# Will this change to a Trainium2 kernel pass its check?

The kernel runs 4 model parts in a row (aimv2, gmlpb, mamba370, rnnt) on the 8 cores of one Trainium2 chip. It is written with Tile and Bass and kept as a source tree under src/, which a build step joins into one file. The check builds it, runs it in the instruction-level simulator with the race detector on, and compares the outputs with a reference. The source before the change passes.

## The change

~~~diff
--- a/src/aimv2/config.py
+++ b/src/aimv2/config.py
@@ -1,12 +1,11 @@
 from src.common.tokens import A, B, C
 T, D, DK = 1280, 1024, 8
 HEADS, E = 8, 128
-HID, HT, TP = 2816, 22, 352
+HID, HT, TP = 2816, 11, 352
 SCALE = 0.088388348
 CHUNKS = [(0, 512), (512, 512), (1024, 256)]
 TILES = T // 128
 PARTS = {"ab": (A + B, range(0, 6)), "c": (C, range(6, 10))}
 TP_TILES = [(0, 128), (128, 128), (256, 96)]
-GROUP = 2
-LOADS = [(0, 4), (4, 4), (8, 4), (12, 4), (16, 4), (20, 2)]
+LOADS = [(0, 4), (4, 4), (8, 3)]
 
--- a/src/aimv2/mlp.py
+++ b/src/aimv2/mlp.py
@@ -1,7 +1,10 @@
-from src.aimv2.config import DK, GROUP, HT, LOADS
+from concourse import bass
+from src.aimv2.config import DK, HT, LOADS
 from src.common.env import ACT, ALU
+from src.common.sends import swap
 from src.common.tables import EXP_TANH, LOG_EXP, use
 N = 96
+COLS = 128 * HT
 def silu_times(env, out, tmp, gate, up):
     nc = env.nc
     nc.scalar.activation(out=tmp, in_=gate, func=ACT.Tanh, scale=0.5)
@@ -11,46 +14,53 @@
     def __init__(self, env):
         self.env, self.w, self.down = env, [], {}
     def load_up(self, first, last):
-        env = self.env
-        src = [env.ins[f"aimv2_w_{n}"].rearrange("(k p) h -> p k h", p=128) for n in ("gate", "up")]
+        env, at = self.env, (self.env.pid % 2) * COLS
+        src = [env.ins[f"aimv2_w_{n}"] for n in ("gate", "up")]
         for i in range(first, last):
             m0, n = LOADS[i]
             w = env.tile(f"w_gu{i}")
             for j in range(2):
-                env.stream.load(w[:, j], src[j][:, :, 128 * m0 : 128 * (m0 + n)])
+                env.stream.load(w[:, j], src[j][:, bass.ds(at + 128 * m0, 128 * n)].rearrange("(k p) h -> p k h", p=128))
             self.w += [(w, m) for m in range(n)]
     def load_down(self, half):
-        w = self.down[half] = self.env.tile(f"w_dn{half}")
-        src = self.env.ins["aimv2_w_down"].rearrange("(h p) d -> p h d", p=128)
-        for h0 in range(0, HT, 11):
-            self.env.stream.load(w[:, h0 : h0 + 11, :], src[:, h0 : h0 + 11, 512 * half : 512 * half + 512])
+        w, at = self.env.tile(f"w_dn{half}"), (self.env.pid % 2) * COLS
+        src = self.env.ins["aimv2_w_down"][bass.ds(at, COLS), 512 * half : 512 * half + 512]
+        self.env.stream.load(w[:], src.rearrange("(h p) d -> p h d", p=128))
+        self.down[half] = w
     def run(self, h2, x2):
-        env, nc, banks = self.env, self.env.nc, self.env.banks([0, 1, 2])
+        env, nc, banks = self.env, self.env.nc, self.env.banks([0, 1])
         self.hid, self.y0T, self.x2 = env.tile("hid_ab"), env.tile("y0T_ab"), x2
         use(env, EXP_TANH)
-        for m0 in range(0, HT, GROUP):
-            ps = banks.tile([128, 2, GROUP, N])
+        for m, (w, i) in enumerate(self.w):
+            ps = banks.tile([128, 2, 2, N])
             for j in range(2):
-                for i in range(GROUP):
-                    w, m = self.w[m0 + i]
-                    for k in range(DK):
-                        nc.tensor.matmul(ps[:, j, i, :], w[:, j, k, 128 * m : 128 * m + 128], h2[:, k, :], start=k == 0, stop=k == DK - 1)
-            env.background("c", 0 if m0 == 0 else 2 if m0 + GROUP == HT else 1)
+                for k in range(DK):
+                    nc.tensor.matmul(ps[:, j], w[:, j, k, 128 * i : 128 * i + 128], h2[:, :, k, :], start=k == 0, stop=k == DK - 1)
+            env.background("c", 0 if m == 0 else 2 if m + 1 == HT else 1)
             env.background("g", 1)
-            silu_times(env, self.hid[:, m0 : m0 + GROUP, :], env.tile("act_ab")[:], ps[:, 0], ps[:, 1])
+            silu_times(env, self.hid[:, m], env.tile("act_ab")[:], ps[:, 0], ps[:, 1])
         use(env, LOG_EXP)
         env.background.finish("g")
-        for _ in self.project(0, 3):
+        for _ in self.project(0, (2, 3)):
             pass
         return self.y0T
-    def project(self, half, bank):
-        nc, acc = self.env.nc, self.env.bank(bank, [128, 4, N])
+    def project(self, half, banks):
+        env, nc = self.env, self.env.nc
+        accs = [env.bank(b, [128, 2, 2, N]) for b in banks]
         for m in range(HT):
             for d in range(4):
-                nc.tensor.matmul(acc[:, d, :], self.down[half][:, m, 128 * d : 128 * d + 128], self.hid[:, m, :], start=m == 0 and d == 0, stop=m == HT - 1 and d == 3)
+                nc.tensor.matmul(accs[d // 2][:, d % 2], self.down[half][:, m, 128 * d : 128 * d + 128], self.hid[:, m], start=m == 0 and d % 2 == 0, stop=m == HT - 1 and d % 2 == 1)
             if m == HT // 2:
                 yield
-        cut = slice(4 * half, 4 * half + 4)
-        nc.vector.tensor_tensor(out=self.y0T[:, cut], in0=acc[:], in1=self.x2[:, cut], op=ALU.add)
+        mine, theirs, got = (env.tile(f"{n}{half}") for n in ("part_own", "part_peer", "part_got"))
+        for j, acc in enumerate(accs):
+            cut = slice(2 * j, 2 * j + 2)
+            (nc.scalar.copy if j else nc.vector.tensor_copy)(out=theirs[:, cut], in_=acc[:, :, 1])
+        swap(env, got[:], theirs[:], half > 0)
+        for j, acc in enumerate(accs):
+            cut, at = slice(2 * j, 2 * j + 2), 4 * half + 2 * j
+            nc.vector.tensor_tensor(out=mine[:, cut], in0=acc[:, :, 0], in1=self.x2[:, at : at + 2], op=ALU.add)
+        yield
+        self.last = nc.vector.tensor_tensor(out=self.y0T[:, 4 * half : 4 * half + 4], in0=mine[:], in1=got[:], op=ALU.add)
         yield
 
--- a/src/aimv2/oproj.py
+++ b/src/aimv2/oproj.py
@@ -19,8 +19,9 @@
     for d in range(DK):
         nc.tensor.matmul(total[:], env.consts.ones[:], sq[:, d, :], start=d == 0, stop=d == DK - 1)
     rsqrt(env, rs[:], total[:], 1.0 / D)
+    own = h2[:, 0] if part == "ab" else h2[:]
     for j in range(2):
         cut = slice(half * j, half * j + half)
-        nc.vector.tensor_tensor(out=h2[:, cut], in0=xg[:, cut], in1=rs[:].unsqueeze(1).to_broadcast([128, half, n]), op=ALU.mult)
+        nc.vector.tensor_tensor(out=own[:, cut], in0=xg[:, cut], in1=rs[:].unsqueeze(1).to_broadcast([128, half, n]), op=ALU.mult)
     return x2, h2, first
 
--- a/src/aimv2/plan.py
+++ b/src/aimv2/plan.py
@@ -11,17 +11,17 @@
         "x_rs": Buf([128, 2], F32, "start", "a_norm", 4),
         "hT": Buf([128, DK, T], BF16, "a_norm", "a_att"),
         "w_qkv": Buf([128, 3, DK, E], BF16, "start", "a_att"),
-        "qT": Buf([128, T], BF16, "a_qkv", "g_in"),
-        "kT": Buf([128, T], BF16, "a_qkv", "g_in"),
-        "v": Buf([128, TILES, E], BF16, "a_qkv", "g_in"),
-        "att_p": Buf([128, T], BF16, "a_att", "g_in", 2),
-        "att_pt": Buf([128, TILES, 128], BF16, "a_att", "g_in", 2),
-        "att_s": Buf([128, 4], F32, "a_att", "g_in", 4),
-        "att_o": Buf([128, E], BF16, "a_att", "g_in", 2),
+        "qT": Buf([128, T], BF16, "a_qkv", "a_mlp"),
+        "kT": Buf([128, T], BF16, "a_qkv", "a_mlp"),
+        "v": Buf([128, TILES, E], BF16, "a_qkv", "a_mlp"),
+        "att_p": Buf([128, T], BF16, "a_att", "a_mlp", 2),
+        "att_pt": Buf([128, TILES, 128], BF16, "a_att", "a_mlp", 2),
+        "att_s": Buf([128, 4], F32, "a_att", "a_mlp", 4),
+        "att_o": Buf([128, E], BF16, "a_att", "a_mlp", 2),
         "w_o": Buf([128, HEADS, 1024], BF16, "a_norm", "g_spat"),
         "w_dn0": Buf([128, HT, 512], BF16, "a_qkv", "a_mlp"),
         "w_dn1": Buf([128, HT, 512], BF16, "m_out", "end"),
-        "hid_ab": Buf([128, HT, 96], BF16, "a_mlp", "end"),
+        "hid_ab": Buf([128, HT, 2, 96], BF16, "a_mlp", "end"),
         "act_ab": Buf([128, 2, 96], F32, "a_mlp", "a_mlp", 3),
         "w_guC": Buf([128, 2, DK, 352], BF16, "g_in", "r_mlp"),
         "w_dnC": Buf([128, 3, 1024], BF16, "g_in", "end"),
@@ -33,7 +33,7 @@
     }
     for i, (_, n) in enumerate(LOADS):
         b[f"w_gu{i}"] = Buf([128, 2, DK, 128 * n], BF16, "a_norm", "a_mlp")
-    for part, att, o, up, end in (("ab", "a_att", "a_oproj", "a_mlp", "end"), ("c", "a_att", "g_in", "m_in", "end")):
+    for part, att, o, up, end in (("ab", "a_att", "a_oproj", "a_mlp", "end"), ("c", "a_att", "a_mlp", "m_in", "end")):
         n = PARTS[part][0]
         b |= {
             f"x_own_{part}": Buf([n, 1024], BF16, "a_norm", "a_att"),
@@ -44,10 +44,14 @@
             f"xg_{part}": Buf([128, DK, n], BF16, o, up),
             f"sq_{part}": Buf([128, DK, n], BF16, o, up),
             f"rs_{part}": Buf([128, n], F32, o, up),
-            f"h2_{part}": Buf([128, DK, n], BF16, o, up),
+            f"h2_{part}": Buf([128, 2, DK, n] if part == "ab" else [128, DK, n], BF16, "start" if part == "ab" else o, up),
             f"y0T_{part}": Buf([128, DK, n], BF16, "a_mlp" if part == "ab" else "r_rec", end),
         }
         for half in range(2):
+            if part == "ab":
+                born, dies = ("a_mlp", "g_in") if half == 0 else ("m_out", "end")
+                b |= {f"part_own{half}": Buf([128, 4, 96], F32, born, dies), f"part_peer{half}": Buf([128, 4, 96], F32, born, dies)}
+                b[f"part_got{half}"] = Buf([128, 4, 96], F32, "start" if half == 0 else born, dies)
             b[f"y0_{part}{half}"] = Buf([n, 512], BF16, "g_in" if part == "ab" else "r_in", "end")
-    return b | vectors.bufs("aimv2", 8, "start", "a_att", "g_in")
+    return b | vectors.bufs("aimv2", 8, "start", "a_att", "a_mlp")
 
--- a/src/aimv2/stages.py
+++ b/src/aimv2/stages.py
@@ -7,12 +7,13 @@
 from src.aimv2.oproj import oproj
 from src.aimv2.qkv import Qkv
 from src.common.exchange import exchange
+from src.common.sends import swap
 from src.common.vectors import Vectors
 class Aimv2:
     def __init__(self, env):
         self.env, ins = env, env.ins
         self.vec = Vectors(env, "aimv2", [("g_m", ins["aimv2_g_m"], 128)])
-        self.qkv, self.mlp = Qkv(env), Mlp(env)
+        self.qkv, self.mlp, self.tp = Qkv(env), Mlp(env), MlpTp(env)
     def attend(self, load_pos):
         env, qkv = self.env, self.qkv
         norm = NormIn(env, qkv)
@@ -24,13 +25,13 @@
         env.load_pid()
         own = {"ab": own_x(env, "ab")}
         self.vec.load()
-        self.mlp.load_up(0, 1)
+        self.mlp.load_up(0, 2)
         self.w_o, self.got, self.mix = env.tile("w_o"), env.tile("got_ab"), {p: env.tile(f"mix_{p}") for p in PARTS}
         env.stream.load(self.w_o[:], env.ins["aimv2_w_o"].rearrange("(k p) d -> p k d", p=128))
         own["c"] = own_x(env, "c")
-        self.mlp.load_up(1, 4)
         load_pos()
-        self.mlp.load_up(4, 5)
+        self.mlp.load_up(2, 3)
+        self.mlp.load_down(0)
         self.xT = {}
         norm.run(lambda: self.xT.update(ab=own_xT(env, "ab", own["ab"], 0)))
         for n in pipelined(env, qkv, [(self.mix["ab"], i) for i in range(6)] + [(self.mix["c"], i) for i in (6, 7)]):
@@ -42,6 +43,7 @@
         env = self.env
         self.x2, self.h2, first = oproj(env, "ab", self.w_o, self.got, self.xT["ab"], self.vec, [0, 1], 2)
         env.stream.hold(first)
+        swap(env, self.h2[:, 1], self.h2[:, 0])
         env.background.add("c", in_background(env, self.qkv, self.mix["c"], (8, 9)))
         env.background.add("c", self.rest_of_c())
     def feed_forward(self):
@@ -54,14 +56,13 @@
         env = self.env
         send(env, "ab", env.y0_rows, 0)
         yield
-        yield from self.mlp.project(1, 7)
+        yield from self.mlp.project(1, (6, 7))
         send(env, "ab", rows(env, "ab", env.y0T, 1, 7), 1)
         yield
     def rest_of_c(self):
         env, got = self.env, self.env.tile("got_c")
         exchange(env, [(got[:], self.mix["c"][:])], True, rearrange="R p S k -> S p R k")
         yield
-        self.tp = MlpTp(env)
         x2, h2, _ = oproj(env, "c", self.w_o, got, self.xT["c"], self.vec, [4, 5], 6)
         yield
         yield from self.tp.run(x2, h2)
--- a/src/common/sends.py
+++ b/src/common/sends.py
@@ -8,6 +8,12 @@
 def route(core):
     peer = get_cc_xor_peer_info(core, core % CORES)
     return peer.peer_pid, peer.peer_routing_id, peer.peer_dma_mask
+def swap(env, dst, src, background=False):
+    with env.tc.collective(replica_groups=GROUP, shared_outs=[dst], sems=1, stream=fresh_stream(env) if background else None) as cc:
+        for arm in env.tc.SwitchCoreId([POOL], n=ARMS):
+            peer = get_cc_xor_peer_info(arm.logical, 1)
+            cc.remote_dma(dst, src, remote_sem=cc.sems[0], pid=peer.peer_pid, routing_id=peer.peer_routing_id, dma_engine_mask=peer.peer_dma_mask)
+        cc.wait_inc(cc.sems[0], get_cc_xor_peer_info(0, 1).peer_dma_mask.bit_count(), acquire=[dst])
 class Outbox:
     def __init__(self, env, index):
         self.env, self.out = env, env.outs[index]
--- a/src/gmlpb/plan.py
+++ b/src/gmlpb/plan.py
@@ -6,11 +6,11 @@
         "g_wp": Buf([128, TILES, T], BF16, "a_norm", "a_oproj"),
         "long_row": Buf([128, HALF], BF16, "start", "r_in"),
         "short_row": Buf([128, T], BF16, "start", "g_out"),
-        "g_w_in": Buf([128, 2, DK, HALF], BF16, "g_in", "g_in"),
+        "g_w_in": Buf([128, 2, DK, HALF], BF16, "a_oproj", "g_in"),
         "g_w_posT": Buf([N, 8, T], BF16, "g_in", "g_spat"),
         "g_wpT": Buf([128, TILES, T], BF16, "a_oproj", "g_in"),
         "g_gain": Buf([N, 2, HALF], BF16, "a_mlp", "g_in"),
-        "g_w_out": Buf([P, CT, D], BF16, "g_in", "g_out"),
+        "g_w_out": Buf([P, CT, D], BF16, "a_oproj", "g_out"),
         "g_ln_c": Buf([128, DK, N], BF16, "g_in", "g_in"),
         "g_ln_sq": Buf([128, DK, N], BF16, "g_in", "g_in"),
         "g_ln_rs": Buf([128, N], F32, "g_in", "g_in"),
--- a/src/schedule.py
+++ b/src/schedule.py
@@ -28,40 +28,39 @@
             aimv2, gmlpb, mamba, rnnt = Aimv2(env), Gmlpb(env), Mamba(env), Rnnt(env)
             aimv2.attend(gmlpb.prm.load_pos)
             aimv2.cross()
-            aimv2.mlp.load_up(5, 6)
             gmlpb.prm.load()
-            aimv2.mlp.load_down(0)
+            gmlpb.prm.load_in()
+            gmlpb.prm.load_out()
             stores = list(gmlpb.prm.turn_pos(range(4), (4, 5, 6, 7)))
             for keep in stores + list(gmlpb.prm.turn_pos((4, 5), (4, 5))):
                 keep()
+            gmlpb.prm.sort_pos()
             gmlpb.prm.vec.turn(6)
             bg.add("g", gmlpb.prm.gains(3))
             aimv2.feed_forward()
-            gmlpb.prm.load_in()
-            gmlpb.prm.load_out()
-            gmlpb.prm.sort_pos()
+            aimv2.tp.load()
             mamba.prm.load()
             gmlpb.norm()
-            aimv2.tp.load()
             warm(env, 4, 0)
             gmlpb.project(aimv2.first_rows)
             bg.add("m", mamba.prm.prepare())
             bg("m", 5)
-            mamba.prm.load_out(0, 6)
             gmlpb.spatial()
             bg("c", 3)
             gmlpb.finish()
-            mamba.prm.load_out(6, 12)
+            mamba.prm.load_out(0, 8)
             bg.finish("m")
             mamba.enter()
-            for _ in mamba.prm.prepare_out(0, 12):
+            for _ in mamba.prm.prepare_out(0, 8):
                 pass
             bg("c", 6)
             mamba.scan()
             gmlpb.emit()
             bg("rest", 1)
-            mamba.prm.load_out(12, 16)
+            mamba.prm.load_out(8, 16)
             rnnt.prm.load()
+            for _ in mamba.prm.prepare_out(8, 12):
+                pass
             for _ in mamba.prm.prepare_out(12, 16):
                 pass
             bg("c", 3)
~~~

## Review

The diff alone is printed so far: it adds a swap collective in src/common/sends.py, halves HT to 11 and moves tile lifetimes. Which files make up src/, so that placement code can be located?

~~~text
$ wc -l src/*
    1 src/NAME
   89 src/aimv2/attention.py
   11 src/aimv2/config.py
   17 src/aimv2/emit.py
   55 src/aimv2/mlp.py
   47 src/aimv2/mlp_tp.py
   77 src/aimv2/norm_in.py
   25 src/aimv2/oproj.py
   52 src/aimv2/plan.py
   51 src/aimv2/qkv.py
   70 src/aimv2/stages.py
  206 src/build.py
   53 src/common/arena.py
   15 src/common/background.py
   30 src/common/consts.py
   22 src/common/env.py
   10 src/common/exchange.py
   24 src/common/norms.py
    7 src/common/rows.py
   35 src/common/sends.py
   14 src/common/shards.py
   12 src/common/stream.py
    6 src/common/tables.py
   15 src/common/tokens.py
   26 src/common/vectors.py
    4 src/common/warm.py
    5 src/gmlpb/config.py
   13 src/gmlpb/out.py
   48 src/gmlpb/params.py
   29 src/gmlpb/plan.py
   34 src/gmlpb/project.py
   13 src/gmlpb/spatial.py
   45 src/gmlpb/stages.py
    6 src/main.py
    9 src/mamba370/config.py
    9 src/mamba370/conv.py
   19 src/mamba370/decay.py
    9 src/mamba370/emit.py
   68 src/mamba370/mix.py
   20 src/mamba370/norm_in.py
   32 src/mamba370/out.py
   70 src/mamba370/params.py
   44 src/mamba370/plan.py
   35 src/mamba370/project.py
   48 src/mamba370/stages.py
    5 src/rnnt/config.py
   19 src/rnnt/drive.py
    9 src/rnnt/emit.py
   34 src/rnnt/mlp.py
   26 src/rnnt/params.py
   25 src/rnnt/plan.py
   34 src/rnnt/recur.py
   13 src/rnnt/stages.py
   83 src/schedule.py
 1778 total
~~~

The list shows 1778 lines, with src/common/arena.py at 53 lines. How does arena.py place tiles by first and last stage?

~~~text
$ cat -n src/common/arena.py | sed -n '1,53p'
1	from dataclasses import dataclass
2	from math import prod
3	from concourse import mybir
4	BF16, F32 = mybir.dt.bfloat16, mybir.dt.float32
5	LIMIT, BANK = 207 * 1024, 2048
6	@dataclass
7	class Buf:
8	    shape: list
9	    dtype: object
10	    born: str
11	    dies: str
12	    slots: int = 1
13	    @property
14	    def bytes(self):
15	        size = prod(self.shape[1:]) * (2 if self.dtype == BF16 else 4)
16	        return (size + 31) // 32 * 32 * self.slots
17	def first_fit(bufs, stages, key):
18	    at, done = {}, []
19	    for name, b in sorted(bufs.items(), key=key):
20	        lo, hi = stages.index(b.born), stages.index(b.dies)
21	        assert lo <= hi, name
22	        off = 0
23	        for o, size, l, h in sorted(done):
24	            if l <= hi and lo <= h and o < off + b.bytes and off < o + size:
25	                off = o + size
26	        at[name] = off
27	        done.append((off, b.bytes, lo, hi))
28	    return max(o + s for o, s, _, _ in done), at
29	def place(bufs, stages):
30	    span = lambda b: stages.index(b.dies) - stages.index(b.born) + 1
31	    keys = [lambda kv: (-kv[1].bytes, kv[0]), lambda kv: (-kv[1].bytes * span(kv[1]), kv[0]), lambda kv: (-span(kv[1]), -kv[1].bytes, kv[0])]
32	    keys += [lambda kv: (kv[1].bytes < 4096, -span(kv[1]), -kv[1].bytes, kv[0]), lambda kv: (kv[1].bytes < 8192, stages.index(kv[1].born), -kv[1].bytes, kv[0])]
33	    top, at = min((first_fit(bufs, stages, k) for k in keys), key=lambda r: r[0])
34	    assert top <= LIMIT, f"SBUF plan needs {top} of {LIMIT} bytes"
35	    return at
36	class Arena:
37	    def __init__(self, env, stages, bufs):
38	        self.bufs, self.at, self.count = bufs, place(bufs, stages), {}
39	        self.sbuf, self.psum = env.pool("arena"), env.psum_pool("banks")
40	    def tile(self, name, shape=None):
41	        b, n = self.bufs[name], self.count.get(name, 0)
42	        self.count[name] = n + 1
43	        off = self.at[name] + b.bytes // b.slots * (n % b.slots)
44	        return self.sbuf.tile(list(shape or b.shape), b.dtype, offset=off, name=f"{name}_{n}")
45	    def bank(self, i, shape, dtype=F32):
46	        n = self.count[i] = self.count.get(i, 0) + 1
47	        return self.psum.tile(list(shape), dtype, offset=BANK * i, name=f"bank{i}_{n}")
48	class Banks:
49	    def __init__(self, arena, banks):
50	        self.arena, self.banks, self.n = arena, list(banks), 0
51	    def tile(self, shape, dtype=F32):
52	        self.n += 1
53	        return self.arena.bank(self.banks[(self.n - 1) % len(self.banks)], shape, dtype)
~~~

The list of files shows src/schedule.py with 83 lines, which the change reorders. In which order do the stages, loads and background pieces stand before the change, and what are the stage names?

~~~text
$ cat -n src/schedule.py | sed -n '1,80p'
1	from concourse import mybir
2	from src.aimv2 import plan as aimv2_plan
3	from src.aimv2.emit import store
4	from src.aimv2.stages import Aimv2
5	from src.common import consts, vectors
6	from src.common.background import Background
7	from src.common.env import Env
8	from src.common.sends import Outbox
9	from src.common.stream import Stream
10	from src.common.warm import warm
11	from src.gmlpb import plan as gmlpb_plan
12	from src.gmlpb.stages import Gmlpb
13	from src.mamba370 import plan as mamba_plan
14	from src.mamba370.stages import Mamba
15	from src.rnnt import plan as rnnt_plan
16	from src.rnnt.stages import Rnnt
17	E = mybir.EngineType
18	STAGES = "start a_norm a_qkv a_att a_oproj a_mlp g_in g_spat g_out m_in m_mix m_out r_in r_rec r_mlp end".split()
19	def run(tc, ins, outs):
20	    bufs = consts.BUFS | aimv2_plan.bufs() | gmlpb_plan.bufs() | mamba_plan.bufs() | rnnt_plan.bufs()
21	    with Env(tc, ins, outs, STAGES, bufs) as env:
22	        env.stream, env.background = Stream(env), Background()
23	        env.outbox = [Outbox(env, i) for i in range(4)]
24	        bg = env.background
25	        with tc.manual_schedule(engines={E.PE, E.Activation, E.DVE, E.SP}):
26	            vectors.clear_rows(env, ("aimv2", "gmlpb", "mamba", "rnnt", "long_row", "short_row", "tiny_row"))
27	            env.consts = consts.Consts(env)
28	            aimv2, gmlpb, mamba, rnnt = Aimv2(env), Gmlpb(env), Mamba(env), Rnnt(env)
29	            aimv2.attend(gmlpb.prm.load_pos)
30	            aimv2.cross()
31	            aimv2.mlp.load_up(5, 6)
32	            gmlpb.prm.load()
33	            aimv2.mlp.load_down(0)
34	            stores = list(gmlpb.prm.turn_pos(range(4), (4, 5, 6, 7)))
35	            for keep in stores + list(gmlpb.prm.turn_pos((4, 5), (4, 5))):
36	                keep()
37	            gmlpb.prm.vec.turn(6)
38	            bg.add("g", gmlpb.prm.gains(3))
39	            aimv2.feed_forward()
40	            gmlpb.prm.load_in()
41	            gmlpb.prm.load_out()
42	            gmlpb.prm.sort_pos()
43	            mamba.prm.load()
44	            gmlpb.norm()
45	            aimv2.tp.load()
46	            warm(env, 4, 0)
47	            gmlpb.project(aimv2.first_rows)
48	            bg.add("m", mamba.prm.prepare())
49	            bg("m", 5)
50	            mamba.prm.load_out(0, 6)
51	            gmlpb.spatial()
52	            bg("c", 3)
53	            gmlpb.finish()
54	            mamba.prm.load_out(6, 12)
55	            bg.finish("m")
56	            mamba.enter()
57	            for _ in mamba.prm.prepare_out(0, 12):
58	                pass
59	            bg("c", 6)
60	            mamba.scan()
61	            gmlpb.emit()
62	            bg("rest", 1)
63	            mamba.prm.load_out(12, 16)
64	            rnnt.prm.load()
65	            for _ in mamba.prm.prepare_out(12, 16):
66	                pass
67	            bg("c", 3)
68	            mamba.finish()
69	            rnnt.prm.fetch("w_o", "w_mup", "w_mdown")
70	            aimv2.mlp.load_down(1)
71	            bg("c", 4)
72	            bg.add("y2", mamba.rest())
73	            rnnt.recur()
74	            store(env, "ab", 0)
75	            env.outbox[1].store([lambda t: t[:, :]])
76	            rnnt.finish()
77	            for name in ("c", "rest"):
78	                bg.finish(name)
79	            env.outbox[2].store([lambda t: t[:, :]])
80	            store(env, "ab", 1)
~~~

Open hazard: sort_pos, load_in and load_out now run ahead of feed_forward. Which tiles does src/gmlpb/params.py take in sort_pos, turn_pos, load_in and load_out?

~~~text
$ cat -n src/gmlpb/params.py | sed -n '1,48p'
1	from src.common.arena import BF16
2	from src.common.rows import broadcast
3	from src.common.tokens import A, B, B0, CORES
4	from src.common.vectors import Vectors
5	from src.gmlpb.config import DK, HALF, N, P, T, TILES
6	class Params:
7	    def __init__(self, env):
8	        self.env, self.ins = env, env.ins
9	    def load_pos(self):
10	        self.wp, self.turned = self.env.tile("g_wp"), self.env.tile("g_wpT")
11	        self.env.stream.load(self.wp[:], self.ins["gmlpb_w_pos0"].rearrange("(s p) t -> p s t", p=128))
12	    def load(self):
13	        env, load, ins = self.env, self.env.stream.load, self.ins
14	        b_in = ins["gmlpb_b_in0"]
15	        self.vec = Vectors(env, "gmlpb", [("g_a", ins["gmlpb_g_a0"], 128), ("b_a", ins["gmlpb_b_a0"], 128), ("b_in", b_in[:HALF], P)])
16	        self.vec.load()
17	        self.rows, self.short = env.rows["long_row"], env.rows["short_row"]
18	        for j, src in enumerate((b_in[HALF:], ins["gmlpb_g_s0"][:], ins["gmlpb_b_s0"][:])):
19	            load(self.rows[32 * j : 32 * j + 1, :], src.unsqueeze(0))
20	        load(self.short[:1, :], ins["gmlpb_b_pos0"].rearrange("s o -> o s"))
21	        load(self.short[32:33, : self.ins["gmlpb_b_out0"].shape[0]], ins["gmlpb_b_out0"][:].unsqueeze(0))
22	    def load_in(self):
23	        self.w_in = self.env.tile("g_w_in")
24	        src = self.ins["gmlpb_w_in0"].rearrange("(k p) c -> p k c", p=128)
25	        for j in (1, 0):
26	            for k in range(0, DK, 2):
27	                self.env.stream.load(self.w_in[:, j, k : k + 2, :], src[:, k : k + 2, HALF * j : HALF * j + HALF])
28	    def load_out(self):
29	        self.w_out = self.env.tile("g_w_out")
30	        self.env.stream.load(self.w_out[:], self.ins["gmlpb_w_out0"].rearrange("(k p) d -> p k d", p=P))
31	    def turn_pos(self, tiles, banks):
32	        env, nc = self.env, self.env.nc
33	        for t, bank in zip(tiles, banks):
34	            ps = env.bank(bank, [128, T], BF16)
35	            for s in range(TILES):
36	                nc.tensor.transpose(out=ps[:, 128 * s : 128 * s + 128], in_=self.wp[:, s, 128 * t : 128 * t + 128], identity=env.consts.ident[:])
37	            yield lambda t=t, ps=ps: (nc.vector.tensor_copy if t % 2 else nc.scalar.copy)(out=self.turned[:, t, :], in_=ps[:])
38	    def sort_pos(self):
39	        self.w_posT = self.env.tile("g_w_posT")
40	        for r in range(CORES):
41	            for at, n, t in ((0, A, A * r), (A, B, B0 + B * r)):
42	                self.env.stream.load(self.w_posT[at : at + n, r, :], self.turned[t % 128 : t % 128 + n, t // 128, :])
43	    def gains(self, bank):
44	        self.gain = self.env.tile("g_gain")
45	        for j in range(2):
46	            for c in range(0, HALF, 512):
47	                broadcast(self.env, self.gain[:, j, c : c + 512], self.rows, slice(c, c + 512), 1 + j, bank)
48	                yield
~~~

schedule.py printed load_in, load_out and sort_pos of gmlpb after feed_forward before the change. Which gmlpb tiles are born and die at which stages in src/gmlpb/plan.py, in particular those that sort_pos could touch ahead of g_in?

~~~text
$ cat -n src/gmlpb/plan.py | sed -n '1,29p'
1	from src.common import vectors
2	from src.common.arena import BF16, F32, Buf
3	from src.gmlpb.config import CT, D, DK, HALF, MY, N, P, T, TILES
4	def bufs():
5	    return vectors.bufs("gmlpb", 24, "a_oproj", "g_in", "g_spat") | {
6	        "g_wp": Buf([128, TILES, T], BF16, "a_norm", "a_oproj"),
7	        "long_row": Buf([128, HALF], BF16, "start", "r_in"),
8	        "short_row": Buf([128, T], BF16, "start", "g_out"),
9	        "g_w_in": Buf([128, 2, DK, HALF], BF16, "g_in", "g_in"),
10	        "g_w_posT": Buf([N, 8, T], BF16, "g_in", "g_spat"),
11	        "g_wpT": Buf([128, TILES, T], BF16, "a_oproj", "g_in"),
12	        "g_gain": Buf([N, 2, HALF], BF16, "a_mlp", "g_in"),
13	        "g_w_out": Buf([P, CT, D], BF16, "g_in", "g_out"),
14	        "g_ln_c": Buf([128, DK, N], BF16, "g_in", "g_in"),
15	        "g_ln_sq": Buf([128, DK, N], BF16, "g_in", "g_in"),
16	        "g_ln_rs": Buf([128, N], F32, "g_in", "g_in"),
17	        "g_h": Buf([128, DK, N], BF16, "g_in", "g_in"),
18	        "g_side": Buf([N, HALF], BF16, "g_in", "g_in"),
19	        "g_st": Buf([N, 3, 6], F32, "g_in", "g_in"),
20	        "g_mv": Buf([N, 2], F32, "g_in", "g_in"),
21	        "g_rs": Buf([N, 1], F32, "g_in", "g_in"),
22	        "g_nrm": Buf([N, HALF], BF16, "g_in", "g_spat"),
23	        "g_side_all": Buf([N, 8, MY], BF16, "a_mlp", "g_spat"),
24	        "g_u": Buf([P, CT, N], BF16, "g_in", "g_out"),
25	        "g_mixed": Buf([P, 2, 8, N], BF16, "g_spat", "g_out"),
26	        "g_got": Buf([P, CT, N], BF16, "a_mlp", "g_out"),
27	        "g_prod": Buf([P, CT, N], BF16, "g_out", "g_out"),
28	        "y1": Buf([N, D], BF16, "g_out", "end"),
29	    }
~~~

gmlpb/plan.py keeps g_w_posT born at g_in while sort_pos runs before the end of a_mlp, so its bytes may lie under a tile ending at a_mlp. sort_pos takes g_w_posT at a fixed offset while tiles of a_mlp may still be read later. Which lines of docs describe the offset argument of a pool tile and what a later overlapping tile waits for?

~~~text
$ grep -rnE 'offset=|overlap.*(tile|offset)|(tile|offset).*overlap' docs
(library or docs, not printed)
~~~

The plan diff shows part of src/aimv2/plan.py, and arena.py line 24 decides overlaps by stages. What are the shapes and stages of the aimv2 tiles in the whole file, for working out who lies where at a_mlp?

~~~text
$ cat -n src/aimv2/plan.py | sed -n '1,52p'
1	from src.aimv2.config import DK, E, HEADS, HT, LOADS, PARTS, T, TILES
2	from src.common import vectors
3	from src.common.arena import BF16, F32, Buf
4	def bufs():
5	    b = {
6	        "x": Buf([128, 1024], BF16, "start", "a_norm", 10),
7	        "xn": Buf([128, 1024], BF16, "a_norm", "a_norm", 4),
8	        "x_sq": Buf([128, 1024], BF16, "a_norm", "a_norm", 2),
9	        "g_a16": Buf([128, DK], BF16, "start", "a_norm"),
10	        "g_a": Buf([128, DK], F32, "start", "a_norm"),
11	        "x_rs": Buf([128, 2], F32, "start", "a_norm", 4),
12	        "hT": Buf([128, DK, T], BF16, "a_norm", "a_att"),
13	        "w_qkv": Buf([128, 3, DK, E], BF16, "start", "a_att"),
14	        "qT": Buf([128, T], BF16, "a_qkv", "g_in"),
15	        "kT": Buf([128, T], BF16, "a_qkv", "g_in"),
16	        "v": Buf([128, TILES, E], BF16, "a_qkv", "g_in"),
17	        "att_p": Buf([128, T], BF16, "a_att", "g_in", 2),
18	        "att_pt": Buf([128, TILES, 128], BF16, "a_att", "g_in", 2),
19	        "att_s": Buf([128, 4], F32, "a_att", "g_in", 4),
20	        "att_o": Buf([128, E], BF16, "a_att", "g_in", 2),
21	        "w_o": Buf([128, HEADS, 1024], BF16, "a_norm", "g_spat"),
22	        "w_dn0": Buf([128, HT, 512], BF16, "a_qkv", "a_mlp"),
23	        "w_dn1": Buf([128, HT, 512], BF16, "m_out", "end"),
24	        "hid_ab": Buf([128, HT, 96], BF16, "a_mlp", "end"),
25	        "act_ab": Buf([128, 2, 96], F32, "a_mlp", "a_mlp", 3),
26	        "w_guC": Buf([128, 2, DK, 352], BF16, "g_in", "r_mlp"),
27	        "w_dnC": Buf([128, 3, 1024], BF16, "g_in", "end"),
28	        "h2_c_all": Buf([128, DK, 512], BF16, "g_in", "r_mlp"),
29	        "act_c": Buf([128, 512], F32, "g_out", "end", 2),
30	        "hid_c": Buf([128, 3, 512], BF16, "g_out", "end"),
31	        "part_c": Buf([128, 8, DK, 64], BF16, "m_out", "end"),
32	        "sums_c": Buf([128, 8, DK, 64], BF16, "r_rec", "end"),
33	    }
34	    for i, (_, n) in enumerate(LOADS):
35	        b[f"w_gu{i}"] = Buf([128, 2, DK, 128 * n], BF16, "a_norm", "a_mlp")
36	    for part, att, o, up, end in (("ab", "a_att", "a_oproj", "a_mlp", "end"), ("c", "a_att", "g_in", "m_in", "end")):
37	        n = PARTS[part][0]
38	        b |= {
39	            f"x_own_{part}": Buf([n, 1024], BF16, "a_norm", "a_att"),
40	            f"xT_{part}": Buf([128, DK, n], BF16, "a_norm" if part == "ab" else "a_att", up),
41	            f"mix_{part}": Buf([128, HEADS, n], BF16, att, up),
42	            f"got_{part}": Buf([128, HEADS, n], BF16, "start" if part == "ab" else o, up),
43	            f"x2_{part}": Buf([128, DK, n], F32, o, end),
44	            f"xg_{part}": Buf([128, DK, n], BF16, o, up),
45	            f"sq_{part}": Buf([128, DK, n], BF16, o, up),
46	            f"rs_{part}": Buf([128, n], F32, o, up),
47	            f"h2_{part}": Buf([128, DK, n], BF16, o, up),
48	            f"y0T_{part}": Buf([128, DK, n], BF16, "a_mlp" if part == "ab" else "r_rec", end),
49	        }
50	        for half in range(2):
51	            b[f"y0_{part}{half}"] = Buf([n, 512], BF16, "g_in" if part == "ab" else "r_in", "end")
52	    return b | vectors.bufs("aimv2", 8, "start", "a_att", "g_in")
~~~

The grep in docs pointed to docs/trainium-docs/programming-models/02-tile.md line 48 on tiles with offset: what happens when an overlapping earlier tile is used after a later tile's first write?

~~~text
$ cat -n docs/trainium-docs/programming-models/02-tile.md | sed -n '46,66p'
(library or docs, not printed)
~~~

02-tile.md says a tile's first write waits for the last use of earlier written tiles on its bytes. So w_dn0 (born a_qkv, now loaded ahead of norm.run) must miss xn and x_sq, and g_w_posT must miss act_ab. Which mamba tiles share the plan?

~~~text
$ cat -n src/mamba370/plan.py | sed -n '1,44p'
1	from src.common import vectors
2	from src.common.arena import BF16, F32, Buf
3	from src.mamba370.config import DK, INNER, MYH, OUT, PACK, T, TAPS, TILES, VAL, WIDTH
4	def bufs():
5	    sp = {f"m_sp{i}": Buf([128, TILES, MYH], F32, "m_in", "m_in") for i in range(2)}
6	    return sp | vectors.bufs("mamba", 32, "g_in", "g_spat", "r_rec") | {
7	        "m_raw": Buf([128, 2, DK, WIDTH], BF16, "g_in", "m_in"),
8	        "m_raw_dt": Buf([128, 2, DK, MYH], BF16, "g_in", "m_in"),
9	        "m_low_dt": Buf([128, MYH], F32, "g_in", "m_in", 2),
10	        "m_low": Buf([128, WIDTH], F32, "g_in", "m_in", 2),
11	        "m_g_a16": Buf([128, 2, DK], BF16, "g_in", "m_in"),
12	        "m_g_a": Buf([128, 2, DK], F32, "g_in", "m_in"),
13	        "m_w": Buf([128, DK, WIDTH + MYH], BF16, "g_in", "m_in"),
14	        "m_diag": Buf([128, 4, TAPS, 128], BF16, "g_in", "m_in"),
15	        "m_heads": Buf([128, 3, MYH], F32, "g_in", "m_mix"),
16	        "tiny_row": Buf([128, 3 * MYH], BF16, "start", "m_in"),
17	        "m_skip": Buf([128, 2, 128], BF16, "g_in", "m_mix"),
18	        "m_w_o": Buf([128, INNER // 128, OUT], BF16, "g_spat", "r_rec"),
19	        "m_junk": Buf([64, 512], BF16, "m_in", "m_in"),
20	        "m_rs": Buf([64, 1], F32, "m_in", "m_in"),
21	        "m_h_rows": Buf([64, 512], BF16, "m_in", "m_in"),
22	        "m_h": Buf([128, DK, 64], BF16, "m_in", "m_in"),
23	        "m_y1T": Buf([128, DK, 64], BF16, "m_in", "m_in"),
24	        "m_h_all": Buf([128, 8, DK, 64], BF16, "m_in", "m_in"),
25	        "m_y1T_all": Buf([128, 8, DK, 64], BF16, "m_in", "m_mix"),
26	        "m_y1T_nat": Buf([128, DK, T], BF16, "m_mix", "m_mix"),
27	        "m_u": Buf([128, 4, 3 + T], BF16, "m_in", "m_mix"),
28	        "m_gate": Buf([128, 2, T], BF16, "m_in", "m_mix"),
29	        "m_dt": Buf([128, TILES, MYH], F32, "m_in", "m_mix"),
30	        "m_da": Buf([128, TILES, MYH], BF16, "m_in", "m_mix"),
31	        "m_run_r": Buf([128, TILES, MYH], F32, "m_in", "m_mix"),
32	        "m_cb": Buf([128, PACK], BF16, "m_in", "m_mix"),
33	        "m_vdt": Buf([128, TILES, VAL], BF16, "m_in", "m_mix"),
34	        "m_arg": Buf([128, T], F32, "m_mix", "m_mix", 3),
35	        "m_fade": Buf([128, PACK], BF16, "m_mix", "m_mix", 3),
36	        "m_send": Buf([128, 2, 8, 64], BF16, "m_mix", "m_out"),
37	        "m_got": Buf([128, 8, 2, 64], BF16, "m_mix", "r_rec"),
38	        "m_sq": Buf([128, 16, 64], BF16, "m_out", "m_out"),
39	        "m_rs_o": Buf([128, 64], F32, "m_out", "r_rec"),
40	        "m_x": Buf([128, DK, 64], BF16, "m_mix", "r_rec"),
41	        "m_y": Buf([128, 4, 64], F32, "m_out", "r_rec", 2),
42	        "y2T": Buf([128, OUT // 128, 64], BF16, "m_out", "end"),
43	        "y2": Buf([64, OUT], BF16, "r_rec", "end"),
44	    }
~~~

Placing w_dn0 and g_w_posT by first_fit needs sizes and stages. The gmlpb and aimv2 plans use names such as HALF, P, CT, N, MY and PARTS (which src/aimv2/config.py makes from A, B and C), and vectors.bufs and consts.BUFS are not yet printed. What values and Buf lines stand in src/common?

~~~text
$ grep -rnE 'Buf\(|def bufs|return \{|BUFS|^[A-Z][A-Z0-9_, ]* = |tile\(' src/common
src/common/tokens.py:1:CORES = 8
src/common/tokens.py:2:A, B, C = 64, 32, 64
src/common/tokens.py:3:B0, C0 = CORES * A, CORES * (A + B)
src/common/tokens.py:4:SEQ = 60
src/common/sends.py:6:ARMS = 128
src/common/sends.py:7:POOL, SP = mybir.EngineType.Pool, mybir.EngineType.SP
src/common/arena.py:4:BF16, F32 = mybir.dt.bfloat16, mybir.dt.float32
src/common/arena.py:5:LIMIT, BANK = 207 * 1024, 2048
src/common/arena.py:40:    def tile(self, name, shape=None):
src/common/arena.py:44:        return self.sbuf.tile(list(shape or b.shape), b.dtype, offset=off, name=f"{name}_{n}")
src/common/arena.py:47:        return self.psum.tile(list(shape), dtype, offset=BANK * i, name=f"bank{i}_{n}")
src/common/arena.py:51:    def tile(self, shape, dtype=F32):
src/common/stream.py:2:SYNC = mybir.DependencyInfo(mybir.DependencyClass.Sync, mybir.DependencyReason.DATA)
src/common/tables.py:1:LOG_EXP, EXP_TANH = "natural_log_exp_and_others", "exp_and_others"
src/common/tables.py:2:GELU, SILU, SIGMOID = "gelu_apprx_tanh_and_others", "silu_and_others", "sigmoid_and_others"
src/common/consts.py:3:LAST = "end"
src/common/consts.py:4:BUFS = {
src/common/consts.py:5:    "one32": Buf([128, 512], F32, "start", "start"),
src/common/consts.py:6:    "ident": Buf([128, 128], BF16, "start", LAST),
src/common/consts.py:7:    "ones": Buf([128, 128], BF16, "start", LAST),
src/common/consts.py:8:    "pick": Buf([128, 4, 128], BF16, "start", LAST),
src/common/consts.py:9:    "mean": Buf([128, 128], BF16, "start", LAST),
src/common/consts.py:10:    "tri": Buf([128, 512], BF16, "start", LAST),
src/common/consts.py:11:    "causal": Buf([128, 128], F32, "start", LAST),
src/common/consts.py:12:    "eps": Buf([128, 1], F32, "start", LAST),
src/common/consts.py:17:        one = env.tile("one32")
src/common/consts.py:18:        self.eps = env.tile("eps")
src/common/consts.py:20:        self.ident, self.ones, self.tri, self.causal = (env.tile(n) for n in ("ident", "ones", "tri", "causal"))
src/common/consts.py:24:        self.mean = env.tile("mean")
src/common/consts.py:26:        self.pick = env.tile("pick")
src/common/vectors.py:2:def bufs(name, n, born, turned, dies):
src/common/vectors.py:3:    return {f"{name}_rows": Buf([128, 128], BF16, "start", turned), f"{name}_cols": Buf([128, n], F32, born, dies)}
src/common/vectors.py:5:    env.rows = {n: env.tile(n if n.endswith("_row") else f"{n}_rows") for n in names}
src/common/vectors.py:14:        self.rows, self.cols = env.rows[name], env.tile(f"{name}_cols")
src/common/env.py:4:ALU, ACT, AX = mybir.AluOpType, mybir.ActivationFunctionType, mybir.AxisListType
src/common/exchange.py:2:GROUP = [list(range(CORES))]
src/common/shards.py:1:ALL = ("core_a", "core_b", "hbm")
src/common/shards.py:4:    return {
src/common/norms.py:16:    ps = banks.tile([128, 1, shape[2]])
src/common/norms.py:22:    rms_scale(env, banks.tile([128, shape[2]])[:], sq[:], rs[:], c[:], nk, size)
~~~

The gmlpb and mamba plans take their dimensions from config files that are not printed yet. What integer constants do those files set?

~~~text
$ grep -rnE '^[A-Z][A-Za-z0-9_, ]* = [^n]*$' src
src/aimv2/config.py:2:T, D, DK = 1280, 1024, 8
src/aimv2/config.py:3:HEADS, E = 8, 128
src/aimv2/config.py:4:HID, HT, TP = 2816, 22, 352
src/aimv2/config.py:5:SCALE = 0.088388348
src/aimv2/config.py:6:CHUNKS = [(0, 512), (512, 512), (1024, 256)]
src/aimv2/config.py:7:TILES = T // 128
src/aimv2/config.py:9:TP_TILES = [(0, 128), (128, 128), (256, 96)]
src/aimv2/config.py:10:GROUP = 2
src/aimv2/config.py:11:LOADS = [(0, 4), (4, 4), (8, 4), (12, 4), (16, 4), (20, 2)]
src/aimv2/norm_in.py:9:DVE_SQUARES = (3, 7)
src/aimv2/mlp.py:4:N = 96
src/aimv2/attention.py:5:HALF = TILES // 2
src/common/tokens.py:1:CORES = 8
src/common/tokens.py:2:A, B, C = 64, 32, 64
src/common/tokens.py:3:B0, C0 = CORES * A, CORES * (A + B)
src/common/tokens.py:4:SEQ = 60
src/common/sends.py:6:ARMS = 128
src/common/arena.py:4:BF16, F32 = mybir.dt.bfloat16, mybir.dt.float32
src/common/arena.py:5:LIMIT, BANK = 207 * 1024, 2048
src/common/consts.py:4:BUFS = {
src/common/shards.py:1:ALL = ("core_a", "core_b", "hbm")
src/gmlpb/config.py:1:T, D, DK = 768, 512, 4
src/gmlpb/config.py:2:HALF, MY, P = 1536, 192, 96
src/gmlpb/config.py:3:CT = HALF // P
src/gmlpb/config.py:4:TILES = T // 128
src/gmlpb/config.py:5:N = 96
src/mamba370/config.py:1:T, D, DK = 512, 512, 4
src/mamba370/config.py:2:HEADS, MYH, E, N = 32, 4, 64, 128
src/mamba370/config.py:3:VAL, INNER, OUT = 256, 2048, 1024
src/mamba370/config.py:4:COLS = {"val": (0, 256), "pg": (256, 256), "gate": (512, 256), "dt": (768, 4)}
src/mamba370/config.py:5:WIDTH = 768
src/mamba370/config.py:6:TILES = T // 128
src/mamba370/config.py:7:TAPS = 4
src/mamba370/config.py:8:PACK = 1280
src/mamba370/config.py:9:REST = {0: (512, 384), 1: (896, 256), 2: (1152, 128)}
src/mamba370/out.py:6:KT = INNER // 128
src/rnnt/config.py:1:STEPS, SEQS = 10, 6
src/rnnt/config.py:2:T = STEPS * SEQS
src/rnnt/config.py:3:D, DK = 512, 4
src/rnnt/config.py:4:GATES, HID, HT = 12, 2048, 16
(43 lines in all)
~~~

stages.py runs the loads ahead of norm.run, and the change puts load_down(0) among them. In src/aimv2/norm_in.py, where are x, xn, x_sq and x_rs first written, in load or in run?

~~~text
$ cat -n src/aimv2/norm_in.py | sed -n '1,77p'
1	from concourse import bass
2	from src.aimv2.config import D, DK, PARTS, TILES
3	from src.common.arena import BF16
4	from src.common.env import ACT, ALU
5	from src.common.norms import rsqrt
6	from src.common.tables import LOG_EXP, use
7	from src.common.tokens import A, B, B0, C, C0
8	from src.common.warm import warm
9	DVE_SQUARES = (3, 7)
10	class NormIn:
11	    def __init__(self, env, qkv):
12	        self.env, self.qkv, self.banks = env, qkv, env.banks([0, 1])
13	        self.x = [env.tile("x") for _ in range(TILES)]
14	    def load(self, tiles):
15	        for i in tiles:
16	            self.env.stream.load(self.x[i][:], self.env.ins["aimv2_x"][128 * i : 128 * i + 128, :])
17	    def squares(self, pair):
18	        env, self.rs = self.env, self.env.tile("x_rs")
19	        for j in range(2):
20	            i, sq = 2 * pair + j, env.tile("x_sq")
21	            x, total = self.x[i][:], self.rs[:, j : j + 1]
22	            if i in DVE_SQUARES:
23	                env.nc.vector.scalar_tensor_tensor(out=sq[:], in0=x, scalar=1.0, in1=x, op0=ALU.mult, op1=ALU.mult, accum_out=total)
24	            else:
25	                env.nc.scalar.activation(out=sq[:], in_=x, func=ACT.Square, accum_out=total)
26	        rsqrt(env, self.rs[:], self.rs[:], 1.0 / D)
27	    def scale(self, pair):
28	        self.xn = [self.env.tile("xn") for _ in range(2)]
29	        for j in range(2):
30	            self.env.nc.vector.tensor_scalar(out=self.xn[j][:], in0=self.x[2 * pair + j][:], scalar1=self.rs[:, j : j + 1], scalar2=None, op0=ALU.mult)
31	    def turn(self):
32	        self.ps = []
33	        for xn in self.xn:
34	            ps, dims = self.banks.tile([128, DK, 128], BF16), xn[:].rearrange("t (p k) -> t k p", k=DK)
35	            for k in range(DK):
36	                self.env.nc.tensor.transpose(out=ps[:, k, :], in_=dims[:, k, :], identity=self.env.consts.ident[:])
37	            self.ps.append(ps)
38	    def store(self, pair):
39	        for j, ps in enumerate(self.ps):
40	            at = 128 * (2 * pair + j)
41	            self.env.nc.vector.tensor_copy(out=self.qkv.hT[:, :, at : at + 128], in_=ps[:])
42	    def run(self, before_last):
43	        env, qkv, pairs = self.env, self.qkv, TILES // 2
44	        use(env, LOG_EXP)
45	        warm(env, 11)
46	        for n in range(pairs):
47	            self.squares(n)
48	            if n:
49	                self.store(n - 1)
50	            self.scale(n)
51	            self.turn()
52	            if n == 0:
53	                qkv.fold(1, env.nc.vector)
54	                qkv.fold(2, env.nc.gpsimd)
55	            if n == 2:
56	                qkv.fold(0, env.nc.vector)
57	            if n < 3:
58	                warm(env, (6, 11, 4)[n])
59	            if n == 4:
60	                qkv.store()
61	            qkv.after_pair(n - 1)
62	        self.store(pairs - 1)
63	        qkv.after_pair(pairs - 1)
64	        qkv.store()
65	        before_last()
66	def own_x(env, part):
67	    xo, x, pid = env.tile(f"x_own_{part}"), env.ins["aimv2_x"], env.pid
68	    for at, n, base in {"ab": ((0, A, 0), (A, B, B0)), "c": ((0, C, C0),)}[part]:
69	        env.stream.load(xo[at : at + n, :], x[bass.ds(pid * n + base, n), :])
70	    return xo
71	def own_xT(env, part, xo, bank):
72	    nc, rows, xT = env.nc, PARTS[part][0], env.tile(f"xT_{part}")
73	    ps = env.bank(bank, [128, DK, rows], BF16)
74	    for k in range(DK):
75	        nc.tensor.transpose(out=ps[:, k, :], in_=xo[:, 128 * k : 128 * k + 128], identity=env.consts.ident[:rows, :rows])
76	    nc.scalar.copy(out=xT[:], in_=ps[:])
77	    return xT
~~~

norm_in.py lines 23, 25 and 30 write x_sq and xn in run, after load_down(0) at its new place. The first key of arena.py puts x_sq on bytes of w_dn0. Is the w_dn0 cycle what the build reports?

## Verdict

1. The change halves HT per core, adds swap, moves some loads earlier and changes tile lives. load_down(0) moves from after cross into attend, ahead of norm.run; w_dn0 keeps born a_qkv.
2. Before, w_dn0 was first written after norm.run had finished with xn and x_sq, so shared bytes were harmless. Tile makes a first write wait for the last use of tiles written earlier on its bytes.
3. Now the w_dn0 load precedes the writes of x_sq and xn (norm_in.py lines 20 to 30). These die at a_norm, so first_fit may overlap them. By the first key, w_gu2 ends at 110592; w_dn0 (11*512*2 = 11264 bytes) takes 110592 to 121856 and x_sq (2*1024*2 = 4096) takes 110592 to 114688.
4. x_sq or xn then waits for the last use of w_dn0, in project(0), which needs the normalised input: a cycle.
5. g_w_posT, by the first key at 49152 to 61440, lies on w_gu0, not on act_ab or att_*: the load only waits.
6. Masks, semaphore supply and banks 6 and 7 stay open, weighing less.

Forecast: deadlock.

## The check

~~~text
tile_stack_aimv2_gmlpb_mamba370_rnnt.py: 52 modules, 1645 lines
E   concourse.bass_interp.DeadlockException: Deadlock detected!
E   Tile w_dn0_0_192 (needed by I-193, InstDMACopy from src/common/stream.py:7) is waiting for a slot of tag 'offset=110592 bytes=11264 bufs=1 align_bytes=32' of pool 'arena' (bufs=1); live tiles on the bytes of that tag's free slots: g_a16_0_153.
E   If tiles on the same bytes must be live at the same time, give one of them other bytes, for example with offset= or a larger ring window.
Core 0 deadlocked waiting for tile slot w_dn0_0_192 (space=SB, bytes=1441792, tag=Some("offset=110592 bytes=11264 bufs=1 align_bytes=32_arena_95")) in I-193
(cores stuck: [0]; every core's waits and its program are in check.log)
1 failed
~~~

## Finding the cause

The build answers with a slot deadlock: w_dn0_0_192 at offset 110592 is waiting while g_a16_0_153 is live on its bytes. Which instructions and tiles does check.log name in that cycle, x_sq and g_a16 among them?

~~~text
$ grep -rnE 'x_sq|g_a16|w_dn0|waiting for' check.log
2:Core 0, ins I-209, InstActivation from src/aimv2/norm_in.py:25 deadlocked waiting for instruction I-193, InstDMACopy from src/common/stream.py:7 to start in instruction I-209
3:Core 0, ins I-211, InstActivation from src/aimv2/norm_in.py:25 deadlocked waiting for instruction I-193, InstDMACopy from src/common/stream.py:7 to start in instruction I-211
4:Core 0, ins I-211, InstActivation from src/aimv2/norm_in.py:25 deadlocked waiting for instruction I-209, InstActivation from src/aimv2/norm_in.py:25 to start in instruction I-211
5:Core 0, ins I-212, InstActivation from src/common/norms.py:5 deadlocked waiting for instruction I-209, InstActivation from src/aimv2/norm_in.py:25 to complete in instruction I-212
6:Core 0, ins I-212, InstActivation from src/common/norms.py:5 deadlocked waiting for instruction I-211, InstActivation from src/aimv2/norm_in.py:25 to complete in instruction I-212
7:Core 0, ins I-213, InstActivation from src/common/norms.py:6 deadlocked waiting for instruction I-212, InstActivation from src/common/norms.py:5 to complete in instruction I-213
8:Core 0, ins I-213, InstActivation from src/common/norms.py:6 deadlocked waiting for instruction I-209, InstActivation from src/aimv2/norm_in.py:25 to complete in instruction I-213
9:Core 0, ins I-213, InstActivation from src/common/norms.py:6 deadlocked waiting for instruction I-211, InstActivation from src/aimv2/norm_in.py:25 to complete in instruction I-213
10:Core 0, ins I-216, InstTensorScalarPtr from src/aimv2/norm_in.py:30 deadlocked waiting for instruction I-213, InstActivation from src/common/norms.py:6 to complete in instruction I-216
11:Core 0, ins I-216, InstTensorScalarPtr from src/aimv2/norm_in.py:30 deadlocked waiting for instruction I-209, InstActivation from src/aimv2/norm_in.py:25 to complete in instruction I-216
12:Core 0, ins I-217, InstTensorScalarPtr from src/aimv2/norm_in.py:30 deadlocked waiting for instruction I-211, InstActivation from src/aimv2/norm_in.py:25 to complete in instruction I-217
13:Core 0, ins I-217, InstTensorScalarPtr from src/aimv2/norm_in.py:30 deadlocked waiting for instruction I-213, InstActivation from src/common/norms.py:6 to complete in instruction I-217
14:Core 0, ins I-217, InstTensorScalarPtr from src/aimv2/norm_in.py:30 deadlocked waiting for instruction I-216, InstTensorScalarPtr from src/aimv2/norm_in.py:30 to start in instruction I-217
15:Core 0, ins I-219, InstMatmult from src/aimv2/norm_in.py:36 deadlocked waiting for instruction I-216, InstTensorScalarPtr from src/aimv2/norm_in.py:30 to complete in instruction I-219
16:Core 0, ins I-220, InstMatmult from src/aimv2/norm_in.py:36 deadlocked waiting for instruction I-216, InstTensorScalarPtr from src/aimv2/norm_in.py:30 to complete in instruction I-220
17:Core 0, ins I-220, InstMatmult from src/aimv2/norm_in.py:36 deadlocked waiting for instruction I-219, InstMatmult from src/aimv2/norm_in.py:36 to start in instruction I-220
[cut]
~~~

The slot message names g_a16_0_153 as the live tile under w_dn0. In src/aimv2/qkv.py, where is g_a16 loaded and where is it last read, inside or outside norm.run?

~~~text
$ cat -n src/aimv2/qkv.py | sed -n '1,51p'
1	from src.aimv2.config import DK, E, SCALE
2	from src.common.env import ACT, ALU
3	class Qkv:
4	    def __init__(self, env):
5	        self.env, self.waiting = env, []
6	        self.hT, self.w = env.tile("hT"), env.tile("w_qkv")
7	        self.qT, self.kT, self.v = (env.tile(n) for n in ("qT", "kT", "v"))
8	        self.banks = env.banks([2, 3, 4, 5])
9	    def load(self, key):
10	        self.env.stream.load(self.w[:, "qkv".index(key)], self.env.ins[f"aimv2_w_{key}"].rearrange("(p k) e -> p k e", k=DK))
11	    def load_gain(self):
12	        self.gain16, self.gain = self.env.tile("g_a16"), self.env.tile("g_a")
13	        self.env.stream.load(self.gain16[:], self.env.ins["aimv2_g_a"].rearrange("(p k) -> p k", k=DK))
14	    def fold(self, j, eng):
15	        if j == 1:
16	            eng.tensor_copy(out=self.gain[:], in_=self.gain16[:])
17	        for k in range(DK):
18	            eng.tensor_scalar(out=self.w[:, j, k, :], in0=self.w[:, j, k, :], scalar1=self.gain[:, k : k + 1], scalar2=None, op0=ALU.mult)
19	    def project(self, j, t0, n):
20	        nc, ps, dst = self.env.nc, self.banks.tile([128, 512]), (self.qT, self.kT)[j]
21	        for k in range(DK):
22	            nc.tensor.matmul(ps[:, :n], self.w[:, j, k, :], self.hT[:, k, t0 : t0 + n], start=k == 0, stop=k == DK - 1)
23	        self.waiting.append((dst[:, t0 : t0 + n], ps[:, :n], 1.0 if j else SCALE))
24	    def store(self):
25	        for out, ps, scale in self.waiting:
26	            self.env.nc.scalar.activation(out=out, in_=ps, func=ACT.Copy, scale=scale)
27	        self.waiting = []
28	    def value(self, tiles, bank):
29	        nc, ps = self.env.nc, self.env.bank(bank, [128, 4, E])
30	        for c, i in enumerate(tiles):
31	            for k in range(DK):
32	                nc.tensor.matmul(ps[:, c, :], self.hT[:, k, 128 * i : 128 * i + 128], self.w[:, 2, k, :], start=k == 0, stop=k == DK - 1)
33	        nc.vector.tensor_copy(out=self.v[:, tiles[0] : tiles[-1] + 1, :], in_=ps[:, : len(tiles)])
34	    def after_pair(self, pair):
35	        if pair == 1:
36	            self.project(1, 0, 512)
37	        if pair == 2:
38	            self.project(0, 0, 512)
39	        if pair == 3:
40	            self.project(1, 512, 512)
41	            self.value(range(4), 6)
42	        if pair == 4:
43	            self.project(1, 1024, 256)
44	    def values_left(self):
45	        self.value(range(4, 8), 7)
46	        self.value(range(8, 10), 6)
47	    def queries_left(self):
48	        self.banks = self.env.banks([7, 6])
49	        self.project(0, 512, 512)
50	        self.project(0, 1024, 256)
51	        self.store()
~~~

src/ now holds the changed kernel, and the build stops with the load I-193 waiting for its slot. Where exactly does load_down(0) stand in the changed src/aimv2/stages.py against norm.run and own_xT?

~~~text
$ cat -n src/aimv2/stages.py | sed -n '17,50p'
17	    def attend(self, load_pos):
18	        env, qkv = self.env, self.qkv
19	        norm = NormIn(env, qkv)
20	        norm.load([0, 1])
21	        qkv.load_gain()
22	        for key, tiles in (("k", (2, 3)), ("q", (4, 5)), ("v", (6, 7, 8, 9))):
23	            qkv.load(key)
24	            norm.load(tiles)
25	        env.load_pid()
26	        own = {"ab": own_x(env, "ab")}
27	        self.vec.load()
28	        self.mlp.load_up(0, 2)
29	        self.w_o, self.got, self.mix = env.tile("w_o"), env.tile("got_ab"), {p: env.tile(f"mix_{p}") for p in PARTS}
30	        env.stream.load(self.w_o[:], env.ins["aimv2_w_o"].rearrange("(k p) d -> p k d", p=128))
31	        own["c"] = own_x(env, "c")
32	        load_pos()
33	        self.mlp.load_up(2, 3)
34	        self.mlp.load_down(0)
35	        self.xT = {}
36	        norm.run(lambda: self.xT.update(ab=own_xT(env, "ab", own["ab"], 0)))
37	        for n in pipelined(env, qkv, [(self.mix["ab"], i) for i in range(6)] + [(self.mix["c"], i) for i in (6, 7)]):
38	            if n == 6:
39	                exchange(env, [(self.got[:], self.mix["ab"][:])], rearrange="R p S k -> S p R k")
40	        self.xT["c"] = own_xT(env, "c", own["c"], 3)
41	        self.vec.turn(4)
42	    def cross(self):
43	        env = self.env
44	        self.x2, self.h2, first = oproj(env, "ab", self.w_o, self.got, self.xT["ab"], self.vec, [0, 1], 2)
45	        env.stream.hold(first)
46	        swap(env, self.h2[:, 1], self.h2[:, 0])
47	        env.background.add("c", in_background(env, self.qkv, self.mix["c"], (8, 9)))
48	        env.background.add("c", self.rest_of_c())
49	    def feed_forward(self):
50	        env = self.env
~~~

check.log lines 2 and 3 show the Square instructions I-209 and I-211 of norm_in.py line 25 waiting for I-193, the w_dn0 load, to start; stages.py line 34 issues it ahead of norm.run at line 36; qkv.py line 16 reads g_a16 in fold. Does the build accept the load once it stands behind norm.run?

The message names w_dn0_0_192 at offset 110592 (11264 bytes), whose load I-193 waits for g_a16_0_153 on the same bytes. g_a16 is read at qkv.py line 16, in fold, which norm.run calls after the first squares (norm_in.py lines 47 and 53). check.log line 2 shows the square I-209 waiting for I-193 to start, since x_sq lies on those bytes and was traced after the load. So I-193 waits for g_a16's reader, which likely stands behind I-209, and I-209 waits for I-193. The plan allows the overlap because w_dn0 is born at a_qkv and g_a16 and x_sq die at a_norm. The change set it off by putting self.mlp.load_down(0) at stages.py line 34, ahead of norm.run, while that birth stayed.

~~~diff
--- a/src/aimv2/stages.py
+++ b/src/aimv2/stages.py
@@ -31,9 +31,9 @@
         own["c"] = own_x(env, "c")
         load_pos()
         self.mlp.load_up(2, 3)
-        self.mlp.load_down(0)
         self.xT = {}
         norm.run(lambda: self.xT.update(ab=own_xT(env, "ab", own["ab"], 0)))
+        self.mlp.load_down(0)
         for n in pipelined(env, qkv, [(self.mix["ab"], i) for i in range(6)] + [(self.mix["c"], i) for i in (6, 7)]):
             if n == 6:
                 exchange(env, [(self.got[:], self.mix["ab"][:])], rearrange="R p S k -> S p R k")
~~~

The slot deadlock on w_dn0 should go, because x_sq and g_a16 then have their last use traced ahead of the load, and the offsets stay as they are. The check likely passes; the swap's semaphores and masks, not read to the end, are the main remaining doubt.

~~~text
tile_stack_aimv2_gmlpb_mamba370_rnnt.py: 52 modules, 1645 lines
E   concourse.bass_interp.WorkerRaceCondition: Worker process crashed during simulation: 1 (exit code 1), 2 (exit code 1), 3 (exit code 1), 4 (exit code 1), 5 (exit code 1), 6 (exit code 1), 7 (exit code 1), 8 (exit code 1)
E   Worker 1 raised bass_rust.SemaphoreRace: core 4 (I-1590) increments semaphore 255:monotonic_255 from 36 to 38 and is ordered neither after Pool (I-994)'s wait for it >= 32 nor after core 0 (I-987) (incremented it to 18), core 5 (I-987) (incremented it to 20), core 2 (I-987) (incremented it to 22), core 6 (I-987) (incremented it to 24), core 1 (I-987) (incremented it to 26), core 4 (I-987) (incremented it to 28), core 7 (I-987) (incremented it to 30), core 3 (I-987) (incremented it to 32), which that wait counted: on hardware it may land first and be what that wait saw instead.
E   (The other workers' errors are in this exception's `raised`, and on stderr.)
1 failed
~~~

The slot deadlock is gone; the run now reports a SemaphoreRace on monotonic_255 between core 4's I-1590 and worker 1's Pool wait I-994. What does check.log say of I-987, I-994 and I-1590?

~~~text
$ grep -rnE 'I-(987|994|1590)\b' check.log
31:bass_rust.SemaphoreRace: core 0 (I-1590) increments semaphore 255:monotonic_255 from 32 to 34 and is ordered neither after Pool (I-990)'s wait for it >= 32 nor after core 0 (I-987) (incremented it to 18), core 5 (I-987) (incremented it to 20), core 2 (I-987) (incremented it to 22), core 6 (I-987) (incremented it to 
47:bass_rust.SemaphoreRace: core 0 (I-1590) increments semaphore 255:monotonic_255 from 32 to 34 and is ordered neither after Pool (I-993)'s wait for it >= 32 nor after core 0 (I-987) (incremented it to 18), core 5 (I-987) (incremented it to 20), core 2 (I-987) (incremented it to 22), core 6 (I-987) (incremented it to 
63:bass_rust.SemaphoreRace: core 0 (I-1590) increments semaphore 255:monotonic_255 from 32 to 34 and is ordered neither after Pool (I-997)'s wait for it >= 32 nor after core 0 (I-987) (incremented it to 18), core 5 (I-987) (incremented it to 20), core 2 (I-987) (incremented it to 22), core 6 (I-987) (incremented it to 
79:bass_rust.SemaphoreRace: core 0 (I-1590) increments semaphore 255:monotonic_255 from 32 to 34 and is ordered neither after Pool (I-996)'s wait for it >= 32 nor after core 0 (I-987) (incremented it to 18), core 5 (I-987) (incremented it to 20), core 2 (I-987) (incremented it to 22), core 6 (I-987) (incremented it to 
95:bass_rust.SemaphoreRace: core 4 (I-1590) increments semaphore 255:monotonic_255 from 36 to 38 and is ordered neither after Pool (I-995)'s wait for it >= 32 nor after core 0 (I-987) (incremented it to 18), core 5 (I-987) (incremented it to 20), core 2 (I-987) (incremented it to 22), core 6 (I-987) (incremented it to 
111:bass_rust.SemaphoreRace: core 4 (I-1590) increments semaphore 255:monotonic_255 from 36 to 38 and is ordered neither after Pool (I-994)'s wait for it >= 32 nor after core 0 (I-987) (incremented it to 18), core 5 (I-987) (incremented it to 20), core 2 (I-987) (incremented it to 22), core 6 (I-987) (incremented it to
127:bass_rust.SemaphoreRace: core 0 (I-1590) increments semaphore 255:monotonic_255 from 34 to 36 and is ordered neither after Pool (I-992)'s wait for it >= 32 nor after core 0 (I-987) (incremented it to 18), core 5 (I-987) (incremented it to 20), core 2 (I-987) (incremented it to 22), core 6 (I-987) (incremented it to
143:bass_rust.SemaphoreRace: core 0 (I-1590) increments semaphore 255:monotonic_255 from 34 to 36 and is ordered neither after Pool (I-991)'s wait for it >= 32 nor after core 0 (I-987) (incremented it to 18), core 5 (I-987) (incremented it to 20), core 2 (I-987) (incremented it to 22), core 6 (I-987) (incremented it to
158:E   Worker 1 raised bass_rust.SemaphoreRace: core 4 (I-1590) increments semaphore 255:monotonic_255 from 36 to 38 and is ordered neither after Pool (I-994)'s wait for it >= 32 nor after core 0 (I-987) (incremented it to 18), core 5 (I-987) (incremented it to 20), core 2 (I-987) (incremented it to 22), core 6 (I-987
~~~

The race is on a monotonic barrier semaphore, and swap shares the default stream unless background is set. The definition of collective starts at lib/concourse/tile.py line 2266: what do the docstrings there say of stream and of bodies that do not hear from every core?

~~~text
$ cat -n lib/concourse/tile.py | sed -n '2266,2345p'
(library or docs, not printed)
~~~

The docstring of _collective_alloc, to which that of collective refers, runs on past line 2345 of lib/concourse/tile.py. How does it choose the barrier semaphore for a named stream, and does a fresh stream get one that no other collective counts on?

~~~text
$ cat -n lib/concourse/tile.py | sed -n '2346,2425p'
(library or docs, not printed)
~~~

tile.py lines 2339 to 2341 say that a stream new to its replica groups adds a set of barrier semaphores (two with alternate_barrier_sems); lines 2363 and 2364 ask for alternate_barrier_sems=True from a caller whose body leaves some cores of a replica group untied. Which source lines do I-987 and I-1590 belong to in check.log?

~~~text
$ cat -n check.log | sed -n '14,48p'
14	INFO: coresim phase fork 8 workers: 0.27s wall, 0.24s cpu in this process
15	INFO: coresim phase copy 0.0 GB of inputs into 8 cores (0.4 GB used in place): 0.02s wall, 0.03s cpu in this process
16	Worker 7 failed:
31	bass_rust.SemaphoreRace: core 0 (I-1590) increments semaphore 255:monotonic_255 from 32 to 34 and is ordered neither after Pool (I-990)'s wait for it >= 32 nor after core 0 (I-987) (incremented it to 18), core 5 (I-987) (incremented it to 20), core 2 (I-987) (incremented it to 22), core 6 (I-987) (incremented it to 24), core 1 (I-987) (incremented it to 26), core 4 (I-987) (incremented it to 28), core 7 (I-987) (incremented it to 30), core 3 (I-987) (incremented it to 32), which that wait counted: on hardware it may land first and be what that wait saw instead.
32	Worker 6 failed:
47	bass_rust.SemaphoreRace: core 0 (I-1590) increments semaphore 255:monotonic_255 from 32 to 34 and is ordered neither after Pool (I-993)'s wait for it >= 32 nor after core 0 (I-987) (incremented it to 18), core 5 (I-987) (incremented it to 20), core 2 (I-987) (incremented it to 22), core 6 (I-987) (incremented it to 24), core 1 (I-987) (incremented it to 26), core 4 (I-987) (incremented it to 28), core 7 (I-987) (incremented it to 30), core 3 (I-987) (incremented it to 32), which that wait counted: on hardware it may land first and be what that wait saw instead.
48	Worker 4 failed:
~~~

check.log names I-987 and I-1590 only by number, not by source line; eight waits I-990 to I-997 on the second barrier of monotonic_255, one per worker, likely come from the switch arms of the first swap. Does giving every swap its own stream order all barrier signals?

The message names barrier semaphore monotonic_255: I-1590 raises it from 32 upward while waits I-990 to I-997 for 32 are not ordered before it. Each barrier adds 8*2 = 16, so the first barrier (to 16) is likely that of exchange got_ab, the second (I-987, 18 to 32) that of the swap in cross, the third (I-1590) that of the swap in project(0). The swap does not pass alternate_barrier_sems, though its transfers tie only pairs of cores. A swap waits for one peer, so a core can signal the third barrier while a distant core has not passed the second, and that signal may be counted there. The added line in sends.py set it off: stream=fresh_stream(env) if background else None. Outbox.send, which is not all-to-all, always takes fresh_stream.

~~~diff
--- a/src/aimv2/mlp.py
+++ b/src/aimv2/mlp.py
@@ -56,7 +56,7 @@
         for j, acc in enumerate(accs):
             cut = slice(2 * j, 2 * j + 2)
             (nc.scalar.copy if j else nc.vector.tensor_copy)(out=theirs[:, cut], in_=acc[:, :, 1])
-        swap(env, got[:], theirs[:], half > 0)
+        swap(env, got[:], theirs[:])
         for j, acc in enumerate(accs):
             cut, at = slice(2 * j, 2 * j + 2), 4 * half + 2 * j
             nc.vector.tensor_tensor(out=mine[:, cut], in0=acc[:, :, 0], in1=self.x2[:, at : at + 2], op=ALU.add)
--- a/src/common/sends.py
+++ b/src/common/sends.py
@@ -8,8 +8,8 @@
 def route(core):
     peer = get_cc_xor_peer_info(core, core % CORES)
     return peer.peer_pid, peer.peer_routing_id, peer.peer_dma_mask
-def swap(env, dst, src, background=False):
-    with env.tc.collective(replica_groups=GROUP, shared_outs=[dst], sems=1, stream=fresh_stream(env) if background else None) as cc:
+def swap(env, dst, src):
+    with env.tc.collective(replica_groups=GROUP, shared_outs=[dst], sems=1, stream=fresh_stream(env)) as cc:
         for arm in env.tc.SwitchCoreId([POOL], n=ARMS):
             peer = get_cc_xor_peer_info(arm.logical, 1)
             cc.remote_dma(dst, src, remote_sem=cc.sems[0], pid=peer.peer_pid, routing_id=peer.peer_routing_id, dma_engine_mask=peer.peer_dma_mask)
~~~

Each swap then counts its single barrier on semaphores of its own stream, and the default stream again carries the exchanges that tie all cores, so the SemaphoreRace on monotonic_255 should go. The check likely passes; semaphore or Pool register supply for two more streams remains a smaller doubt.

~~~text
tile_stack_aimv2_gmlpb_mamba370_rnnt.py: 52 modules, 1645 lines
Relative error of output 0 in the simulator: 3.546e-03
Relative error of output 1 in the simulator: 5.655e-03
Relative error of output 2 in the simulator: 7.378e-03
Relative error of output 3 in the simulator: 8.672e-03
1 passed
~~~

The fix was run again with one part left out at a time (lines of the changed kernel):
- src/aimv2/mlp.py:59: needed; without it: E   TypeError: common_sends__swap() takes 3 positional arguments but 4 were given
- src/aimv2/stages.py:34: needed; without it: E   concourse.bass_interp.DeadlockException: Deadlock detected!
- src/aimv2/stages.py:37: needed; without it: E   KeyError: 0
- src/common/sends.py:11: needed; without it: E   concourse.bass_interp.WorkerRaceCondition: Worker process crashed during simulation: 1 (exit code 1), 2 (exit code 1), 3 (exit code 1), 4 (exit code 1), 5 (exit code 1), 6 (exit code 1), 7 (exit c

## Why

With load_down(0) ahead of norm.run in src/aimv2/stages.py the build deadlocked: the load of w_dn0 (I-193) waited for bytes on which g_a16 was live, while the square I-209 waited for I-193 to start. norm.run reads g_a16 in fold, after its first squares. The load behind norm.run ended that deadlock; restoring the early call alone brought a deadlock back.

The first patch slipped in leaving the swaps of cross and project(0) on the default stream, though each core swaps with one peer only: the run raised a SemaphoreRace on monotonic_255. With every swap on a fresh stream the check passed. No check output ties I-987 or I-1590 to source lines.

In these runs the early load deadlocked and swaps on the default stream raced, while the load behind norm.run, with any swap on a fresh stream, held.

Read before the verdict: src/common/arena.py:1-53, src/schedule.py:1-80, src/gmlpb/params.py:1-48, src/gmlpb/plan.py:1-29, src/aimv2/plan.py:1-52, docs/trainium-docs/programming-models/02-tile.md:46-66, src/mamba370/plan.py:1-44, src/aimv2/norm_in.py:1-77.
